# Will this change to a Trainium2 kernel pass its check?

The kernel runs 3 model parts in a row (ast, sdxl, stablelm) on the 8 cores of one Trainium2 chip. It is written with Tile and Bass and kept as a source tree under src/, which a build step joins into one file. The check builds it, runs it in the instruction-level simulator with the race detector on, and compares the outputs with a reference. The source before the change passes.

## The change

~~~diff
--- a/src/ast/attention.py
+++ b/src/ast/attention.py
@@ -9,9 +9,9 @@
 from src.common.shapes import CORES, PART, even_pieces
 from src.common.units import Attention, Unit
 def follow(env, i, cols):
-    columns = Gathered(env, f"a{i}.1", cfg.COLS)
+    columns = Gathered(env, f"a{i}.1", cfg.COLS, cfg.GATHER_WAVES)
     at = i * cfg.COLS
-    return Follow(env, env.tile("a.x")[:], env.tile(f"a{i}.n1")[:], "work0", cfg.EPS, columns.mine, columns.half, lambda k: cols.col("g_a", at + k), lambda k: cols.col("b_a", at + k))
+    return Follow(env, env.tile("a.x")[:], env.tile(f"a{i}.n1")[:], "work0", cfg.EPS, columns.mine, columns.size, lambda k: cols.col("g_a", at + k), lambda k: cols.col("b_a", at + k))
 def first(env, cols):
     ahead, x = follow(env, 0, cols), env.tile("a.x")
     with Section(env, "a0_norm") as s:
@@ -21,16 +21,16 @@
             ahead.added(at, size, s.do("dve", env.nc.vector.tensor_copy, x[:, here], env.tile("a.xin")[:, here]))
         ahead.end()
 def gather(env, i):
-    Gathered(env, f"a{i}.1", cfg.COLS).send()
+    Gathered(env, f"a{i}.1", cfg.COLS, cfg.GATHER_WAVES).send()
 def attend(env, i, cols):
-    source, weight = Gathered(env, f"a{i}.1", cfg.COLS), env.tile(f"a{i}.wqkv")
+    source, weight = Gathered(env, f"a{i}.1", cfg.COLS, cfg.GATHER_WAVES), env.tile(f"a{i}.wqkv")
     outs = [env.tile(f"a{i}.mu{u}") for u in range(3)]
     with Section(env, f"a{i}_attention") as s:
         banks = Banks(env)
         s.warm(banks.flat(3), cfg.WARM)
         made, columns = {}, [slice(j * PART, (j + 1) * PART) for j in range(3)]
         jobs = [Job(weight, columns[j], bank, lambda token, j=j: made.update({j: token})) for j, bank in enumerate((4, 6, 2))]
-        products.run(s, banks, source.group, jobs, products.halves(cfg.COLS), begun=env.stream.signal)
+        products.run(s, banks, source.group, jobs, source.rounds(), begun=env.stream.signal)
         keys = [qkv.key(s, banks, 4, part, slot, made[0], cols.col("b_k", i, part)) for slot, part in enumerate((LOW, HIGH))]
         queries = [qkv.query(s, banks, 6, part, unit, half, made[1], cols.col("b_q", i, part)) for unit, part, half in ((0, LOW, 0), (1, LOW, 1), (2, HIGH, None))]
         banks.release(4, 2, *keys)
@@ -38,8 +38,8 @@
         units = [Unit(u, slot, outs[u], (queries[u],), (keys[slot],), ()) for u, slot in enumerate((0, 0, 1))]
         work = Attention(s, banks, units)
         work.ahead(0, 0)
-        ready = qkv.value(s, banks, 2, PART, slice(0, 2), made[2], env.tile("vt0"), 7, cols.col("b_v", i))
-        work.ahead(0, 1, 2)
+        ready = qkv.value(s, banks, 2, PART, slice(0, 2), made[2], env.tile("vt0"), (6, 7), cols.col("b_v", i), lambda: work.ahead(0, 1))
+        work.ahead(0, 2)
         for unit in units:
             unit.ready_v = ready
         work.run()
--- a/src/ast/config.py
+++ b/src/ast/config.py
@@ -5,6 +5,7 @@
 WHOLE = 1
 HIDDEN = 3072 // CORES // PART
 WARM, WARM_UP, WARM_OUT, WARM_NORM, WARM_SUM = 18, 24, 6, 10, 8
+GATHER_WAVES = 3
 EPS = "eps5"
 PAIR, ALL = ("core_a", "core_b"), ("core_a", "core_b", "hbm")
 SHARDING = {
--- a/src/ast/mlp.py
+++ b/src/ast/mlp.py
@@ -9,13 +9,13 @@
 from src.common.shapes import PART
 from src.common.shares import Shares
 def follow(env, i, cols):
-    columns = Gathered(env, f"a{i}.2", cfg.COLS)
+    columns = Gathered(env, f"a{i}.2", cfg.COLS, cfg.GATHER_WAVES)
     at = i * cfg.COLS
-    return Follow(env, env.tile("a.x")[:], env.tile(f"a{i}.n2")[:], "work1", cfg.EPS, columns.mine, columns.half, lambda k: cols.col("g_m", at + k), lambda k: cols.col("b_m", at + k))
+    return Follow(env, env.tile("a.x")[:], env.tile(f"a{i}.n2")[:], "work1", cfg.EPS, columns.mine, columns.size, lambda k: cols.col("g_m", at + k), lambda k: cols.col("b_m", at + k))
 def gather(env, i):
-    Gathered(env, f"a{i}.2", cfg.COLS).send()
+    Gathered(env, f"a{i}.2", cfg.COLS, cfg.GATHER_WAVES).send()
 def forward(env, i, cols):
-    source, shares = Gathered(env, f"a{i}.2", cfg.COLS), Shares(env, f"a{i}", WAVES)
+    source, shares = Gathered(env, f"a{i}.2", cfg.COLS, cfg.GATHER_WAVES), Shares(env, f"a{i}", WAVES)
     weight = env.tile(f"a{i}.wup")
     with Section(env, f"a{i}_mlp") as s:
         banks = Banks(env)
--- a/src/ast/plan.py
+++ b/src/ast/plan.py
@@ -5,7 +5,7 @@
 from src.common.shapes import BF16, CORES, F32, HEAD, PART, SHARD
 FIRST_COLUMNS = cfg.LAYERS * 2 * cfg.COLS
 COLUMNS = cfg.LAYERS * (2 * cfg.COLS + 3 + cfg.HIDDEN)
-WAVES = (3, 3)
+WAVES = (3, 2, 1)
 def layer(i):
     a = f"a{i}"
     before, early = (("setup", "setup"), ("a0.sum", "a0.mnorm"))[i]
@@ -17,12 +17,12 @@
         Buffer(f"{a}.wup", [PART, cfg.COLS, cfg.HIDDEN * PART], BF16, mlp, f"{a}.up"),
         Buffer(f"{a}.wdown", [PART, cfg.HIDDEN, cfg.WIDTH], BF16, mlp, f"{a}.up"),
         Buffer(f"{a}.n1", [SHARD, cfg.WIDTH], BF16, before, f"{a}.norm"),
-        *gathered.buffers(f"{a}.1", cfg.COLS, SHARD, before, f"{a}.qkv", early),
+        *gathered.buffers(f"{a}.1", cfg.COLS, cfg.GATHER_WAVES, SHARD, before, f"{a}.qkv", early),
         *(Buffer(f"{a}.mu{u}", [HEAD, CORES, HALF], BF16, f"{a}.qkv", f"{a}.out") for u in range(2 * cfg.WHOLE + 1)),
         Buffer(f"{a}.mf", [HEAD, CORES, 2, HALF], BF16, f"{a}.qkv", f"{a}.out"),
         Buffer(f"{a}.ms", [HEAD, CORES, HALF], BF16, f"{a}.qkv", f"{a}.out"),
         Buffer(f"{a}.n2", [SHARD, cfg.WIDTH], BF16, f"{a}.out", f"{a}.mnorm"),
-        *gathered.buffers(f"{a}.2", cfg.COLS, SHARD, f"{a}.out", f"{a}.up", f"{a}.qkv"),
+        *gathered.buffers(f"{a}.2", cfg.COLS, cfg.GATHER_WAVES, SHARD, f"{a}.out", f"{a}.up", f"{a}.qkv"),
         Buffer(f"{a}.hid", [PART, cfg.HIDDEN, CORES * SHARD], BF16, f"{a}.up", f"{a}.up"),
         *shares.buffers(a, WAVES, f"{a}.mnorm", f"{a}.sum"),
     ]
--- a/src/common/follow.py
+++ b/src/common/follow.py
@@ -2,9 +2,9 @@
 from src.common.shapes import PART
 BANKS = ((4, 5), (6, 7))
 class Follow:
-    def __init__(self, env, x, normed, work, eps, columns, half, gain, bias, pick=slice(None)):
+    def __init__(self, env, x, normed, work, eps, columns, wave, gain, bias, pick=slice(None)):
         self.env, self.x, self.normed, self.work, self.eps = env, x, normed, work, eps
-        self.columns, self.half, self.gain, self.bias, self.pick = columns, half, gain, bias, pick
+        self.columns, self.wave, self.gain, self.bias, self.pick = columns, wave, gain, bias, pick
         self.rows, self.width = x.shape
     def begin(self, s, banks):
         self.s, self.norm = s, Norm(s, banks, self.env.tile(self.work), self.eps, self.rows)
@@ -15,10 +15,14 @@
     def end(self):
         self.norm.scale()
         blocks = self.normed.shape[1] // PART
-        halves = [range(at, min(at + self.half, blocks)) for at in range(0, blocks, self.half)]
-        applied = [self.apply(ks[0] * PART, (ks[-1] + 1) * PART) for ks in halves]
-        turned = [self.norm.turn(self.normed, ks, banks, needs) for ks, banks, needs in zip(halves, BANKS, applied)]
-        for ks, banks, (places, tokens) in zip(halves, BANKS, turned):
+        waves = [range(at, at + self.wave) for at in range(0, blocks, self.wave)]
+        applied = {}
+        for i, ks in enumerate(waves):
+            for j in (i, i + 1):
+                if j < len(waves) and j not in applied:
+                    applied[j] = self.apply(waves[j][0] * PART, (waves[j][-1] + 1) * PART)
+            banks = BANKS[i % 2]
+            places, tokens = self.norm.turn(self.normed, ks, banks, applied[i])
             self.norm.spread(ks, places, tokens, banks, self.columns, self.gain, self.bias, self.pick)
 class FollowRounded(Follow):
     def __init__(self, env, x, y, *rest, **more):
--- a/src/common/gathered.py
+++ b/src/common/gathered.py
@@ -1,28 +1,31 @@
 from src.common.arena import Buffer
 from src.common.shapes import BF16, CORES, PART
 GROUP = 4
-def buffers(tag, cols, sent, first, last, free):
-    half = [PART, cols // 2, sent]
+def buffers(tag, cols, waves, sent, first, last, free):
+    size = cols // waves
     return [
         b
-        for i in (0, 1)
+        for i in range(waves)
         for b in (
-            Buffer(f"{tag}.hs{i}", half, BF16, first, last),
-            Buffer(f"{tag}.h{i}", [PART, CORES, cols // 2, sent], BF16, free, last),
+            Buffer(f"{tag}.hs{i}", [PART, size, sent], BF16, first, last),
+            Buffer(f"{tag}.h{i}", [PART, CORES, size, sent], BF16, free, last),
         )
     ]
 class Gathered:
-    def __init__(self, env, tag, cols):
-        self.env, self.half = env, cols // 2
-        self.sent = [env.tile(f"{tag}.hs{i}") for i in (0, 1)]
-        self.every = [env.tile(f"{tag}.h{i}") for i in (0, 1)]
+    def __init__(self, env, tag, cols, waves):
+        self.env, self.size, self.waves = env, cols // waves, waves
+        assert self.size * waves == cols
+        self.sent = [env.tile(f"{tag}.hs{i}") for i in range(waves)]
+        self.every = [env.tile(f"{tag}.h{i}") for i in range(waves)]
     def mine(self, k):
-        return self.sent[k // self.half][:, k % self.half, :]
+        return self.sent[k // self.size][:, k % self.size, :]
     def send(self):
         flat = "p r k t -> p r (k t)", "p k t -> p (k t)"
         self.env.exchange.gather([(dst[:].rearrange(flat[0]), src[:].rearrange(flat[1])) for dst, src in zip(self.every, self.sent)])
+    def rounds(self):
+        return [range(at, at + self.size) for at in range(0, self.size * self.waves, self.size)]
     def tokens(self, k, cores, t=slice(None)):
-        return self.every[k // self.half][:, cores, k % self.half, t]
+        return self.every[k // self.size][:, cores, k % self.size, t]
     def group(self, k, i):
         return self.tokens(k, slice(i * GROUP, (i + 1) * GROUP))
 
--- a/src/common/mlp.py
+++ b/src/common/mlp.py
@@ -23,7 +23,7 @@
         return done
 def up(s, banks, source, depth, jobs):
     for first in range(0, len(jobs), len(PAIRS)):
-        rounds = [range(depth)] if first else products.halves(depth)
+        rounds = [range(depth)] if first else source.rounds()
         products.run(s, banks, source.group, jobs[first : first + len(PAIRS)], rounds, begun=None if first else s.env.stream.signal)
 def down(s, banks, hidden, weight, depth, shares, turn):
     env = s.env
--- a/src/common/products.py
+++ b/src/common/products.py
@@ -22,8 +22,6 @@
                     other()
             if last:
                 job.done(made)
-def halves(depth):
-    return [range(depth // 2), range(depth // 2, depth)]
 def pair(banks, bank, rows):
     return banks.view(bank, 2)[rows, :, :PIECE]
 def wide(ap):
--- a/src/common/qkv.py
+++ b/src/common/qkv.py
@@ -17,18 +17,19 @@
     if bias is None:
         return s.do("dve", env.nc.vector.tensor_scalar_mul, out, src, SCALE, needs=(made,))
     return s.do("dve", env.nc.vector.tensor_scalar, out=out, in0=src, scalar1=bias, scalar2=SCALE, op0=ALU.add, op1=ALU.mult, needs=(made,))
-def value(s, banks, bank, rows, slots, made, vt, spare, bias=None):
+def value(s, banks, bank, rows, slots, made, vt, spare, bias=None, between=lambda: None):
     env, half = s.env, TOKENS // PART // 2
     flat = evacuate(s, wide(vt[:rows, :]), pair(banks, bank, slice(0, rows)), bias, made)
     banks.release(bank, 2, flat)
-    out = banks.flat(spare)[:, : half * rows].rearrange("p (b n) -> p b n", n=rows)
+    between()
     tokens = []
-    for i in (0, 1):
+    for i, bank in enumerate(spare):
+        out = banks.flat(bank)[:, : half * rows].rearrange("p (b n) -> p b n", n=rows)
         for b in range(half):
             at = (i * half + b) * PART
-            turned = s.matmul(out[:, b, :], vt[:rows, at : at + PART], env.tile("ident")[:rows, :rows], needs=(flat, *banks.needs(spare)), mark=b == half - 1)
+            turned = s.matmul(out[:, b, :], vt[:rows, at : at + PART], env.tile("ident")[:rows, :rows], needs=(flat, *banks.needs(bank)), mark=b == half - 1)
         dst = env.tile("v")[:, i * half : (i + 1) * half, slots, :HEAD]
         tokens.append(s.do("act", env.nc.scalar.copy, dst, out.rearrange("p b (n e) -> p b n e", e=HEAD), needs=(turned,)))
-        banks.release(spare, 1, tokens[-1])
+        banks.release(bank, 1, tokens[-1])
     return tokens
 
--- a/src/common/rows.py
+++ b/src/common/rows.py
@@ -8,9 +8,10 @@
         follow.begin(s, banks)
         outs = [banks.flat(i)[:SHARD, :size] for i, (_, size) in enumerate(cuts)]
         s.warm(banks.flat(0), warm[0])
-        first = [(env.tile("ones")[:1, :SHARD], bias), *early]
         for out, (at, size) in zip(outs, cuts):
-            s.accumulate(out, [(lhs, rows[:, at : at + size]) for lhs, rows in first], stop=False, mark=False)
+            s.matmul(out, env.tile("ones")[:1, :SHARD], bias[:, at : at + size], stop=False)
+        for out, (at, size) in zip(outs, cuts):
+            s.accumulate(out, [(lhs, rows[:, at : at + size]) for lhs, rows in early], start=False, stop=False, mark=False)
         for out, (at, size) in zip(outs, cuts):
             made = s.accumulate(out, [(lhs, rows[:, at : at + size]) for lhs, rows in late], start=False)
             here = x[:, at : at + size]
--- a/src/common/units.py
+++ b/src/common/units.py
@@ -2,7 +2,7 @@
 from src.common.heads import HALF, UNIT
 from src.common.shapes import ACT, ALU, AXIS, BF16, F32, HEAD, PART, TOKENS
 BUFS = 2
-WARM = 8
+WARM = 4
 BLOCKS, CUTS = TOKENS // PART, UNIT // PART
 def buffers(first, last):
     return [
--- a/src/sdxl/attention.py
+++ b/src/sdxl/attention.py
@@ -10,12 +10,12 @@
 from src.sdxl import config as cfg, cross
 UNIT_SLOTS = (0, 0, 1, 1, 2)
 def follow(env, cols, before):
-    columns, (x, y) = Gathered(env, "s.1", cfg.COLS), before
-    return FollowRounded(env, x, y, env.tile("s.n1")[:], "work0", cfg.EPS, columns.mine, columns.half, lambda k: cols.col("g_a", k), lambda k: cols.col("b_a", k))
+    columns, (x, y) = Gathered(env, "s.1", cfg.COLS, cfg.GATHER_WAVES), before
+    return FollowRounded(env, x, y, env.tile("s.n1")[:], "work0", cfg.EPS, columns.mine, columns.size, lambda k: cols.col("g_a", k), lambda k: cols.col("b_a", k))
 def gather(env):
-    Gathered(env, "s.1", cfg.COLS).send()
+    Gathered(env, "s.1", cfg.COLS, cfg.GATHER_WAVES).send()
 def attend(env):
-    source, weight = Gathered(env, "s.1", cfg.COLS), env.tile("s.wqkv")
+    source, weight = Gathered(env, "s.1", cfg.COLS, cfg.GATHER_WAVES), env.tile("s.wqkv")
     outs = [env.tile(f"s.mu{u}") for u in range(len(UNIT_SLOTS))]
     with Section(env, "s_attention") as s:
         banks = Banks(env)
@@ -23,7 +23,7 @@
         made = {}
         def job(j, bank, rows=PART):
             return Job(weight, slice(j * PART, j * PART + rows), bank, lambda token: made.update({j: token}))
-        products.run(s, banks, source.group, [job(0, 4), job(1, 6), job(2, 2)], products.halves(cfg.COLS), begun=env.stream.signal)
+        products.run(s, banks, source.group, [job(0, 4), job(1, 6), job(2, 2)], source.rounds(), begun=env.stream.signal)
         keys = [qkv.key(s, banks, bank, part, slot, made[j]) for slot, (j, bank, part) in enumerate(((0, 4, LOW), (0, 4, HIGH), (2, 2, LOW)))]
         places = ((1, 6, LOW, 0), (1, 6, LOW, 1), (1, 6, HIGH, 0), (1, 6, HIGH, 1), (2, 2, HIGH, None))
         queries = [qkv.query(s, banks, bank, part, unit, half, made[j]) for unit, (j, bank, part, half) in enumerate(places)]
@@ -34,8 +34,8 @@
         work = Attention(s, banks, units)
         beside = iter([lambda b=b: work.ahead(0, b) for b in range(3)])
         products.run(s, banks, source.group, [job(4, 6, HEAD), job(3, 4)], [range(cfg.COLS)], beside=beside)
-        ready = qkv.value(s, banks, 6, HEAD, slice(2, 3), made[4], env.tile("vt1"), 7)
-        ready += qkv.value(s, banks, 4, PART, slice(0, 2), made[3], env.tile("vt0"), 7)
+        ready = qkv.value(s, banks, 6, HEAD, slice(2, 3), made[4], env.tile("vt1"), (7, 7))
+        ready += qkv.value(s, banks, 4, PART, slice(0, 2), made[3], env.tile("vt0"), (7, 7))
         for unit in units:
             unit.ready_v = ready
         work.run()
--- a/src/sdxl/config.py
+++ b/src/sdxl/config.py
@@ -7,6 +7,7 @@
 MINE = (WHOLE + 1) * HEAD
 HIDDEN = 5120 // CORES // PART
 WARM, WARM_UP, WARM_OUT, WARM_NORM, WARM_SUM = 18, 24, 6, 10, 8
+GATHER_WAVES = 5
 EPS = "eps5"
 PAIR, ALL = ("core_a", "core_b"), ("core_a", "core_b", "hbm")
 SHARDING = {
--- a/src/sdxl/mlp.py
+++ b/src/sdxl/mlp.py
@@ -9,12 +9,12 @@
 from src.sdxl import config as cfg
 from src.sdxl.plan import WAVES
 def follow(env, cols):
-    columns = Gathered(env, "s.2", cfg.COLS)
-    return Follow(env, env.tile("s.x")[:], env.tile("s.n2")[:], "work0", cfg.EPS, columns.mine, columns.half, lambda k: cols.col("g_m", k), lambda k: cols.col("b_m", k))
+    columns = Gathered(env, "s.2", cfg.COLS, cfg.GATHER_WAVES)
+    return Follow(env, env.tile("s.x")[:], env.tile("s.n2")[:], "work0", cfg.EPS, columns.mine, columns.size, lambda k: cols.col("g_m", k), lambda k: cols.col("b_m", k))
 def gather(env):
-    Gathered(env, "s.2", cfg.COLS).send()
+    Gathered(env, "s.2", cfg.COLS, cfg.GATHER_WAVES).send()
 def forward(env, cols):
-    source, shares = Gathered(env, "s.2", cfg.COLS), Shares(env, "s", WAVES)
+    source, shares = Gathered(env, "s.2", cfg.COLS, cfg.GATHER_WAVES), Shares(env, "s", WAVES)
     gate, lin = env.tile("s.wgate"), env.tile("s.wup")
     with Section(env, "s_mlp") as s:
         banks = Banks(env)
--- a/src/sdxl/plan.py
+++ b/src/sdxl/plan.py
@@ -4,7 +4,7 @@
 from src.common.shapes import BF16, CORES, F32, HEAD, PART, SHARD
 from src.sdxl import config as cfg
 COLUMNS = 6 * cfg.COLS + 2 * cfg.HIDDEN
-WAVES = (5, 5)
+WAVES = (4, 3, 2, 1)
 SLOTS = cfg.WHOLE + 1
 def memory():
     return [
@@ -19,7 +19,7 @@
 def cross():
     pairs = cfg.WIDTH // PART
     return [
-        Buffer("s.wcq", [PART, cfg.COLS, cfg.WIDTH], BF16, "s.qkv", "s.cross"),
+        Buffer("s.wcq", [PART, cfg.COLS, cfg.WIDTH], BF16, "a1.up", "s.cross"),
         Buffer("s.wco", [PART, cfg.COLS, cfg.WIDTH], BF16, "s.qkv", "s.cout"),
         Buffer("s.cn", [SHARD, cfg.WIDTH], BF16, "s.out", "s.cross"),
         Buffer("s.ch", [PART, cfg.COLS, SHARD], BF16, "s.out", "s.cross"),
@@ -38,21 +38,21 @@
         *cross(),
         Buffer("s.x", [SHARD, cfg.WIDTH], F32, "s.norm", "s.sum"),
         Buffer("s.wqkv", [PART, cfg.COLS, 3 * cfg.MINE], BF16, "a1.qkv", "s.qkv"),
-        Buffer("s.wof", [PART, CORES, cfg.WIDTH], BF16, "s.qkv", "s.out"),
-        Buffer("s.wos", [HEAD, CORES // 2, cfg.WIDTH], BF16, "s.qkv", "s.out"),
+        Buffer("s.wof", [PART, CORES, cfg.WIDTH], BF16, "a1.qkv", "s.out"),
+        Buffer("s.wos", [HEAD, CORES // 2, cfg.WIDTH], BF16, "a1.qkv", "s.out"),
         Buffer("s.wgate", [PART, cfg.COLS, cfg.HIDDEN * PART], BF16, "s.attn", "s.up"),
         Buffer("s.wup", [PART, cfg.COLS, cfg.HIDDEN * PART], BF16, "s.attn", "s.up"),
         Buffer("s.wdown", [PART, cfg.HIDDEN, cfg.WIDTH], BF16, "s.attn", "s.up"),
         Buffer("s.n1", [SHARD, cfg.WIDTH], BF16, "a1.sum", "s.norm"),
-        *gathered.buffers("s.1", cfg.COLS, SHARD, "a1.sum", "s.qkv", "a1.mnorm"),
+        *gathered.buffers("s.1", cfg.COLS, cfg.GATHER_WAVES, SHARD, "a1.sum", "s.qkv", "a1.mnorm"),
         *(Buffer(f"s.mu{u}", [HEAD, CORES, HALF], BF16, "s.qkv", "s.out") for u in range(2 * cfg.WHOLE + 1)),
         Buffer("s.mf", [PART, CORES, 2, HALF], BF16, "s.attn", "s.out"),
         Buffer("s.ms", [HEAD, CORES, HALF], BF16, "s.attn", "s.out"),
         Buffer("s.n2", [SHARD, cfg.WIDTH], BF16, "s.cout", "s.mnorm"),
-        *gathered.buffers("s.2", cfg.COLS, SHARD, "s.cout", "s.up", "s.cross"),
+        *gathered.buffers("s.2", cfg.COLS, cfg.GATHER_WAVES, SHARD, "s.cout", "s.up", "s.cross"),
         Buffer("s.hid", [PART, cfg.HIDDEN, CORES * SHARD], BF16, "s.up", "s.up"),
         *shares.buffers("s", WAVES, "s.mnorm", "s.sum"),
         Buffer("y1", [SHARD, cfg.WIDTH], BF16, "s.sum", "s.publish"),
-        Buffer("y1.all", [SHARD, CORES, cfg.WIDTH], BF16, "s.up", "l.out"),
+        Buffer("y1.all", [SHARD, CORES, cfg.WIDTH], BF16, "s.sum", "l.out"),
     ]
 
--- a/src/stablelm/attention.py
+++ b/src/stablelm/attention.py
@@ -8,18 +8,18 @@
 from src.stablelm.plan import EARLIEST, MEETINGS, ROWS
 from src.stablelm.project import BLOCKS, Projection
 def follow(env, cols, before):
-    columns, (x, y) = Gathered(env, "l", cfg.COLS), before
+    columns, (x, y) = Gathered(env, "l", cfg.COLS, cfg.GATHER_WAVES), before
     gain, bias = (lambda k: cols.col("g_a", k)), (lambda k: cols.col("b_a", k))
-    return FollowRounded(env, x, y, env.tile("l.n")[:], "work1", cfg.EPS, columns.mine, columns.half, gain, bias, slice(1, SHARD, 2))
+    return FollowRounded(env, x, y, env.tile("l.n")[:], "work1", cfg.EPS, columns.mine, columns.size, gain, bias, slice(1, SHARD, 2))
 def gather(env):
-    Gathered(env, "l", cfg.COLS).send()
+    Gathered(env, "l", cfg.COLS, cfg.GATHER_WAVES).send()
 def attend(env, cols):
     mixed = [env.tile(f"l.m{j}") for j in range(BLOCKS)]
     outs = [mixed[i // 2][i % 2 * HEAD : (i % 2 + 1) * HEAD, :] for i in range(cfg.HEADS)]
     with Section(env, "l_attention") as s:
         banks = Banks(env)
         s.warm(banks.flat(0), cfg.WARM)
-        work = Projection(s, banks, cols, Gathered(env, "l", cfg.COLS))
+        work = Projection(s, banks, cols, Gathered(env, "l", cfg.COLS, cfg.GATHER_WAVES))
         work.products()
         heads = Heads(s, banks, work.ready, outs)
         heads.run()
--- a/src/stablelm/config.py
+++ b/src/stablelm/config.py
@@ -7,6 +7,7 @@
 MINE = HEADS * HEAD
 TURNED = 16
 WARM = 16
+GATHER_WAVES = 4
 EPS = "eps6"
 ALL = ("core_a", "core_b", "hbm")
 SHARDING = {
--- a/src/stablelm/plan.py
+++ b/src/stablelm/plan.py
@@ -26,7 +26,7 @@
         *columns.buffers("l", COLUMNS, "l.vectors", "l.vectors", "l.qkv"),
         *tables(),
         Buffer("l.n", [SHARD, cfg.WIDTH], BF16, "s.sum", "l.norm"),
-        *gathered.buffers("l", cfg.COLS, cfg.SENT, "s.sum", "l.qkv", "s.mnorm"),
+        *gathered.buffers("l", cfg.COLS, cfg.GATHER_WAVES, cfg.SENT, "s.sum", "l.qkv", "s.down"),
         Buffer("l.wqkv", [PART, cfg.COLS, 3 * cfg.MINE], BF16, "s.up", "l.qkv"),
         Buffer("l.wo", [PART, cfg.COLS, cfg.MINE], BF16, "s.up", "l.out"),
         *(Buffer(f"l.flat{i}", [PART, cfg.TOKENS], BF16, "l.qkv", "l.qkv") for i in range(4)),
~~~

## Review

The diff lowers WARM in src/common/units.py and moves block 1 of the work.ahead calls of src/ast/attention.py into a callback inside qkv.value, whose transposes now use banks 6 and 7. Which banks do ahead, warm and run of Attention write, and what do they wait on?

~~~text
$ cat -n src/common/units.py | sed -n '1,80p'
1	from src.common.arena import Buffer
2	from src.common.heads import HALF, UNIT
3	from src.common.shapes import ACT, ALU, AXIS, BF16, F32, HEAD, PART, TOKENS
4	BUFS = 2
5	WARM = 8
6	BLOCKS, CUTS = TOKENS // PART, UNIT // PART
7	def buffers(first, last):
8	    return [
9	        b
10	        for i in range(BUFS)
11	        for b in (
12	            Buffer(f"weights{i}", [PART, BLOCKS, UNIT], BF16, first, last),
13	            Buffer(f"rinv{i}", [HEAD, UNIT], F32, first, last),
14	            Buffer(f"neg{i}", [PART, 8], BF16, first, last),
15	        )
16	    ]
17	class Unit:
18	    def __init__(self, unit, slot, out, ready_q, ready_k, ready_v):
19	        self.unit, self.slot, self.out, self.ready_q, self.ready_k, self.ready_v = unit, slot, out, ready_q, ready_k, ready_v
20	class Attention:
21	    def __init__(self, s, banks, units):
22	        self.s, self.env, self.banks, self.units = s, s.env, banks, units
23	        self.row, self.weighed, self.summed, self.mixed = {}, {}, {}, {}
24	    def work(self, name, i):
25	        return self.env.tile(f"{name}{i % BUFS}")
26	    def score(self, i, b):
27	        s, u, half, bank = self.s, self.units[i], TOKENS // 2, (CUTS * i + b) % 2 * 2
28	        q, k, out = self.env.tile("q")[:, u.unit, b * PART : (b + 1) * PART], self.env.tile("k")[:, u.slot, :], self.banks.view(bank, 2)[:, :, :half]
29	        needs = (*u.ready_q, *u.ready_k, *self.banks.needs(bank, 2))
30	        for h in (0, 1):
31	            made = s.matmul(out[:, h, :], q, k[:, h * half : (h + 1) * half], needs=needs, mark=h == 1)
32	        least = self.work("neg", i)[:, b : b + 1]
33	        self.least = s.do("dve", self.env.nc.vector.tensor_reduce, out=least, in_=out, axis=AXIS.XY, op=ALU.max, negate=True, needs=(made,))
34	        self.banks.release(bank, 2, self.least)
35	    def turn(self, i):
36	        s, env, bank = self.s, self.env, 7
37	        neg, row = self.work("neg", i), self.banks.flat(bank)[:1, :UNIT]
38	        needs = (self.least, *self.banks.needs(bank))
39	        for b in range(CUTS):
40	            turned = s.matmul(row[:, b * PART : (b + 1) * PART], neg[:, b : b + 1], env.tile("ident")[:], needs=needs, mark=b == CUTS - 1)
41	        self.row[i] = s.do("dve", env.nc.vector.tensor_copy, env.tile("q")[HEAD : HEAD + 1, self.units[i].unit, :], row, needs=(turned,))
42	        self.banks.release(bank, 1, self.row[i])
43	    def weigh(self, i, j):
44	        s, u, bank = self.s, self.units[i], 4
45	        out, k = self.banks.view(bank, 2)[:, :, :UNIT], self.env.tile("k")[:, u.slot, :]
46	        for n in (0, 1):
47	            at = (2 * j + n) * PART
48	            made = s.matmul(out[:, n, :], k[:, at : at + PART], self.env.tile("q")[:, u.unit, :], needs=(self.row[i], *self.banks.needs(bank, 2)), mark=n == 1)
49	        token = s.do("act", self.env.nc.scalar.activation, self.work("weights", i)[:, 2 * j : 2 * j + 2, :], out, ACT.Exp, needs=(made, self.summed.get(i - BUFS)))
50	        self.weighed[i, j] = token
51	        self.banks.release(bank, 2, token)
52	    def sum(self, i, j):
53	        s, u, bank = self.s, self.units[i], 6
54	        out, v, weights = self.banks.flat(bank)[:, :UNIT], self.env.tile("v"), self.work("weights", i)
55	        pairs = [(v[:, b, u.slot, :], weights[:, b, :]) for b in (2 * j, 2 * j + 1)]
56	        needs = (self.weighed[i, j], *u.ready_v, *(self.banks.needs(bank) if j == 0 else ()))
57	        self.summed[i] = s.accumulate(out, pairs, needs, j == 0, 2 * j + 2 == BLOCKS, 2 * j + 2 == BLOCKS)
58	    def log(self, i):
59	        sums, needs = self.banks.flat(6)[HEAD:, :UNIT], (self.summed[i], self.mixed.get(i - BUFS))
60	        self.logs = self.s.do("act", self.env.nc.scalar.activation, self.work("rinv", i)[:], sums, ACT.Ln, needs=needs)
61	    def invert(self, i):
62	        rinv = self.work("rinv", i)[:]
63	        self.inverse = self.s.do("act", self.env.nc.scalar.activation, rinv, rinv, ACT.Exp, scale=-1.0, needs=(self.logs,))
64	    def divide(self, i):
65	        s, by_core, bank = self.s, "p (s t) -> p s t", 6
66	        sums, inverse = (ap.rearrange(by_core, t=HALF) for ap in (self.banks.flat(bank)[:HEAD, :UNIT], self.work("rinv", i)[:]))
67	        out = self.units[i].out
68	        self.mixed[i] = s.do("dve", self.env.nc.vector.tensor_tensor, out=out[:], in0=sums, in1=inverse, op=ALU.mult, needs=(self.inverse,))
69	        self.banks.release(bank, 1, self.mixed[i], self.inverse)
70	    def ahead(self, i, *blocks):
71	        if i < len(self.units):
72	            for b in blocks:
73	                self.score(i, b)
74	    def run(self):
75	        n = len(self.units)
76	        self.s.warm(self.banks.flat(6), WARM)
77	        self.turn(0)
78	        self.ahead(1, 0, 1)
79	        for i in range(n):
80	            self.weigh(i, 0)
~~~

Line 76 of src/common/units.py calls s.warm(banks.flat(6), WARM) with no needs argument; turn writes bank 7 with banks.needs, score uses pairs 0 and 2. Bank 6 is now also a value transpose bank. How do warm, matmul and do of Section, imported by src/ast/attention.py, wait?

~~~text
$ cat -n src/common/section.py | sed -n '1,80p'
1	ENGINES = ("pe", "act", "dve", "pool")
2	class Token:
3	    def __init__(self, engine, value):
4	        self.engine, self.value = engine, value
5	class Semaphores:
6	    def __init__(self, env, sets=2):
7	        self.sets = [{e: env.tc.alloc_semaphore(f"section{i}_{e}") for e in ENGINES} for i in range(sets)]
8	        self.turn = 0
9	    def take(self):
10	        self.turn += 1
11	        return self.sets[self.turn % len(self.sets)]
12	class Section:
13	    def __init__(self, env, name):
14	        self.env, self.name, self.sems = env, name, env.semaphores.take()
15	        nc = env.nc
16	        self.queues = {"pe": nc.tensor, "act": nc.scalar, "dve": nc.vector, "pool": nc.gpsimd}
17	        self.count, self.seen, self.tiles = dict.fromkeys(ENGINES, 0), {}, {}
18	        self.last = {e: {} for e in ENGINES}
19	        self.open = {e: set() for e in ENGINES}
20	    def __enter__(self):
21	        self.done = {}
22	        self.body = self.env.tc.tile_critical(name=self.name, done=self.done)
23	        self.body.__enter__()
24	        return self
25	    def __exit__(self, *error):
26	        assert error[0] or not any(self.open.values()), f"{self.name}: the last matmul does not count"
27	        for engine in ENGINES:
28	            for name, value in self.last[engine].items():
29	                self.done.setdefault((self.sems[engine], value), []).append(self.tiles[name][:])
30	            if self.count[engine]:
31	                self.done.setdefault((self.sems[engine], self.count[engine]), [])
32	        return self.body.__exit__(*error)
33	    def need(self, engine, *tokens):
34	        for token in tokens:
35	            if token is not None and self.seen.get((engine, token.engine), 0) < token.value:
36	                self.queues[engine].wait_ge(self.sems[token.engine], token.value)
37	                self.seen[engine, token.engine] = token.value
38	    def touch(self, engine, aps):
39	        for ap in aps:
40	            name = getattr(getattr(ap, "tensor", None), "name", None)
41	            if name in self.env.arena.by_tensor:
42	                self.tiles[name] = self.env.arena.by_tensor[name]
43	                self.open[engine].add(name)
44	    def mark(self, engine, instruction):
45	        instruction.then_inc(self.sems[engine], 1)
46	        self.count[engine] += 1
47	        for name in self.open[engine]:
48	            self.last[engine][name] = self.count[engine]
49	        self.open[engine].clear()
50	        return Token(engine, self.count[engine])
51	    def do(self, engine, call, *args, needs=(), **kwargs):
52	        if engine == "pool" and self.count[engine]:
53	            needs = (*needs, Token(engine, self.count[engine]))
54	        self.need(engine, *needs)
55	        self.touch(engine, (*args, *kwargs.values()))
56	        return self.mark(engine, call(*args, **kwargs))
57	    def matmul(self, out, lhs, rhs, start=True, stop=True, needs=(), mark=False):
58	        self.need("pe", *needs)
59	        self.touch("pe", (out, lhs, rhs))
60	        instruction = self.env.nc.tensor.matmul(out, lhsT=lhs, rhs=rhs, start=start, stop=stop)
61	        return self.mark("pe", instruction) if mark else None
62	    def accumulate(self, out, pairs, needs=(), start=True, stop=True, mark=True):
63	        last, token = len(pairs) - 1, None
64	        for i, (lhs, rhs) in enumerate(pairs):
65	            token = self.matmul(out, lhs, rhs, start and i == 0, stop and i == last, needs if i == 0 else (), mark and i == last)
66	        return token
67	    def warm(self, out, count):
68	        zeros = self.env.tile("zeros")
69	        for i in range(count):
70	            self.matmul(out, zeros[:, : out.shape[0]], zeros[:, : out.shape[1]], mark=i == count - 1)
~~~

Section.warm passes no needs. Hazards: warm on bank 6 against the act copy of value; Follow reusing banks 4 to 7; arena bytes; exchange counts with more waves; leftover halves names. From the hunk of src/common/qkv.py: which engines evacuate banks 6 and 7 before value, and what do the transposes wait on?

~~~text
$ cat -n src/common/qkv.py | sed -n '1,36p'
1	from src.common.gathered import GROUP
2	from src.common.heads import HALF, SCALE
3	from src.common.products import pair, wide
4	from src.common.shapes import ACT, ALU, HEAD, PART, SHARD, TOKENS
5	def key(s, banks, bank, rows, slot, made, bias=None):
6	    out = wide(s.env.tile("k")[:HEAD, slot, :])
7	    return evacuate(s, out, pair(banks, bank, rows), bias, made)
8	def evacuate(s, out, src, bias, *needs):
9	    if bias is None:
10	        return s.do("act", s.env.nc.scalar.copy, out, src, needs=needs)
11	    return s.do("act", s.env.nc.scalar.activation, out, src, ACT.Identity, bias=bias, needs=needs)
12	def query(s, banks, bank, rows, unit, half, made, bias=None):
13	    env = s.env
14	    out = env.tile("q")[:HEAD, unit, :].rearrange("p (g r t) -> p g r t", r=GROUP, t=HALF)
15	    src = pair(banks, bank, rows).rearrange("p g (r t) -> p g r t", t=SHARD)
16	    src = env.columns(src, env.odd * HALF, HALF) if half is None else src[..., half * HALF : (half + 1) * HALF]
17	    if bias is None:
18	        return s.do("dve", env.nc.vector.tensor_scalar_mul, out, src, SCALE, needs=(made,))
19	    return s.do("dve", env.nc.vector.tensor_scalar, out=out, in0=src, scalar1=bias, scalar2=SCALE, op0=ALU.add, op1=ALU.mult, needs=(made,))
20	def value(s, banks, bank, rows, slots, made, vt, spare, bias=None):
21	    env, half = s.env, TOKENS // PART // 2
22	    flat = evacuate(s, wide(vt[:rows, :]), pair(banks, bank, slice(0, rows)), bias, made)
23	    banks.release(bank, 2, flat)
24	    out = banks.flat(spare)[:, : half * rows].rearrange("p (b n) -> p b n", n=rows)
25	    tokens = []
26	    for i in (0, 1):
27	        for b in range(half):
28	            at = (i * half + b) * PART
29	            turned = s.matmul(out[:, b, :], vt[:rows, at : at + PART], env.tile("ident")[:rows, :rows], needs=(flat, *banks.needs(spare)), mark=b == half - 1)
30	        dst = env.tile("v")[:, i * half : (i + 1) * half, slots, :HEAD]
31	        tokens.append(s.do("act", env.nc.scalar.copy, dst, out.rearrange("p b (n e) -> p b n e", e=HEAD), needs=(turned,)))
32	        banks.release(spare, 1, tokens[-1])
33	    return tokens
~~~

From the diff's removed names halves and half, and its Banks and norm calls: which lines still use a removed name, and where are needs, release, turn and spread defined?

~~~text
$ grep -rnE 'halves|\.half\b|Gathered\(|Follow(Rounded)?\(|def (needs|release|flat|view|turn|spread|gather|needed|rounds)\b|gather\(|WAVES' src
src/sdxl/cross.py:19:    return Follow(env, env.tile("s.x")[:], env.tile("s.cn")[:], "work1", cfg.EPS, lambda k: columns[:, k, :], cfg.COLS // 2, lambda k: cols.col("g_c", k), lambda k: cols.col("b_c", k))
src/sdxl/layer.py:16:        "s.norm": lambda: (attention.gather(env), enter(env, env.tile("y0"))),
src/sdxl/layer.py:22:        "s.mnorm": lambda: mlp.gather(env),
src/sdxl/layer.py:34:    env.exchange.gather([(every[:], env.tile("y1")[:])])
src/sdxl/mlp.py:10:from src.sdxl.plan import WAVES
src/sdxl/mlp.py:12:    columns = Gathered(env, "s.2", cfg.COLS)
src/sdxl/mlp.py:13:    return Follow(env, env.tile("s.x")[:], env.tile("s.n2")[:], "work0", cfg.EPS, columns.mine, columns.half, lambda k: cols.col("g_m", k), lambda k: cols.col("b_m", k))
src/sdxl/mlp.py:14:def gather(env):
src/sdxl/mlp.py:15:    Gathered(env, "s.2", cfg.COLS).send()
src/sdxl/mlp.py:17:    source, shares = Gathered(env, "s.2", cfg.COLS), Shares(env, "s", WAVES)
src/sdxl/mlp.py:31:    Shares(env, "s", WAVES).send()
src/sdxl/mlp.py:33:    Shares(env, "s", WAVES).add(env.tile("s.x")[:], env.tile("s.bdown")[:], follow, warm=(cfg.WARM_SUM, cfg.WARM_NORM))
src/sdxl/plan.py:7:WAVES = (5, 5)
src/sdxl/plan.py:54:        *shares.buffers("s", WAVES, "s.mnorm", "s.sum"),
src/sdxl/memory.py:26:    env.exchange.gather([(keys[:].rearrange(flat[1]), k[:].rearrange(flat[0])), (vals[:].rearrange(flat[1]), v[:].rearrange(flat[0]))])
src/sdxl/attention.py:13:    columns, (x, y) = Gathered(env, "s.1", cfg.COLS), before
src/sdxl/attention.py:14:    return FollowRounded(env, x, y, env.tile("s.n1")[:], "work0", cfg.EPS, columns.mine, columns.half, lambda k: cols.col("g_a", k), lambda k: cols.col("b_a", k))
src/sdxl/attention.py:15:def gather(env):
src/sdxl/attention.py:16:    Gathered(env, "s.1", cfg.COLS).send()
src/sdxl/attention.py:18:    source, weight = Gathered(env, "s.1", cfg.COLS), env.tile("s.wqkv")
src/sdxl/attention.py:26:        products.run(s, banks, source.group, [job(0, 4), job(1, 6), job(2, 2)], products.halves(cfg.COLS), begun=env.stream.signal)
src/common/products.py:25:def halves(depth):
src/common/norm.py:27:    def turn(self, normed, ks, banks, needs):
src/common/norm.py:37:    def spread(self, ks, places, tokens, banks, out, gain, bias, pick):
src/common/units.py:35:    def turn(self, i):
src/common/banks.py:8:    def view(self, bank, count=1):
src/common/banks.py:13:    def flat(self, bank):
src/common/banks.py:15:    def needs(self, bank, count=1):
src/common/banks.py:17:    def release(self, bank, count, *tokens):
src/common/mlp.py:26:        rounds = [range(depth)] if first else products.halves(depth)
src/common/columns.py:18:    def turn(self):
src/common/gathered.py:16:        self.env, self.half = env, cols // 2
src/common/gathered.py:20:        return self.sent[k // self.half][:, k % self.half, :]
src/common/gathered.py:23:        self.env.exchange.gather([(dst[:].rearrange(flat[0]), src[:].rearrange(flat[1])) for dst, src in zip(self.every, self.sent)])
src/common/gathered.py:25:        return self.every[k // self.half][:, cores, k % self.half, t]
src/common/exchange.py:15:    def gather(self, pairs):
src/common/follow.py:7:        self.columns, self.half, self.gain, self.bias, self.pick = columns, half, gain, bias, pick
src/common/follow.py:18:        halves = [range(at, min(at + self.half, blocks)) for at in range(0, blocks, self.half)]
src/common/follow.py:19:        applied = [self.apply(ks[0] * PART, (ks[-1] + 1) * PART) for ks in halves]
src/common/follow.py:20:        turned = [self.norm.turn(self.normed, ks, banks, needs) for ks, banks, needs in zip(halves, BANKS, applied)]
(69 lines in all)
~~~

Of the 69 matches the printed ones show src/sdxl/cross.py passing cfg.COLS // 2 to Follow, and norm.turn and norm.spread at lines 27 and 37 of src/common/norm.py. In qkv, value evacuates and copies on act. Does norm.turn wait for a bank's earlier reader when the new third wave reuses it?

~~~text
$ cat -n src/common/norm.py | sed -n '1,50p'
1	from src.common.shapes import ACT, ALU, PART
2	STAT = 6
3	MEAN, VAR, RSTD = 48, 49, 50
4	WORK = 64
5	class Norm:
6	    def __init__(self, s, banks, work, eps, rows):
7	        self.s, self.env, self.banks, self.work, self.eps, self.rows, self.count = s, s.env, banks, work, eps, rows, 0
8	    def one(self, column):
9	        return self.work[: self.rows, column : column + 1]
10	    def slot(self):
11	        self.count += 1
12	        return self.work[: self.rows, (self.count - 1) * STAT : self.count * STAT]
13	    def stats(self, view, *needs):
14	        self.last = self.s.do("dve", self.env.nc.vector.bn_stats, out=self.slot(), in_=view, needs=needs)
15	    def again(self, index):
16	        src = self.work[: self.rows, index * STAT : (index + 1) * STAT]
17	        self.last = self.s.do("dve", self.env.nc.vector.tensor_copy, self.slot(), src, needs=(self.last,))
18	    def scale(self):
19	        s, nc = self.s, self.env.nc
20	        stats = self.work[: self.rows, : self.count * STAT].rearrange("p (n s) -> p n s", s=STAT)
21	        both = s.do("dve", nc.vector.bn_aggr, out=self.work[: self.rows, MEAN : MEAN + 2], in_=stats, needs=(self.last,))
22	        log = s.do("act", nc.scalar.activation, self.one(RSTD), self.one(VAR), ACT.Ln, bias=self.env.tile(self.eps)[: self.rows, :], needs=(both,))
23	        self.ready = s.do("act", nc.scalar.activation, self.one(RSTD), self.one(RSTD), ACT.Exp, scale=-0.5, needs=(log,))
24	    def apply(self, out, view):
25	        nc = self.env.nc
26	        return self.s.do("dve", nc.vector.tensor_scalar, out=out, in0=view, scalar1=self.one(MEAN), scalar2=self.one(RSTD), op0=ALU.subtract, op1=ALU.mult, needs=(self.ready,))
27	    def turn(self, normed, ks, banks, needs):
28	        ident, places, tokens = self.env.tile("ident"), {}, [None, None]
29	        for i, k in enumerate(ks):
30	            out = self.banks.flat(banks[i % 2])[:, i // 2 * self.rows : (i // 2 + 1) * self.rows]
31	            places[k] = out
32	            last = i >= len(ks) - 2
33	            token = self.s.matmul(out, normed[:, k * PART : (k + 1) * PART], ident[: self.rows, : self.rows], needs=(*needs, *self.banks.needs(banks[i % 2])), mark=last)
34	            if last:
35	                tokens[i % 2] = token
36	        return places, tokens
37	    def spread(self, ks, places, tokens, banks, out, gain, bias, pick):
38	        s, nc, done = self.s, self.env.nc, [None, None]
39	        for i, k in enumerate(ks):
40	            src, needs = places[k][:, pick], (tokens[i % 2],)
41	            if i % 2:
42	                done[1] = s.do("act", nc.scalar.activation, out(k), src, ACT.Identity, bias=bias(k), scale=gain(k), needs=needs)
43	            else:
44	                done[0] = s.do("dve", nc.vector.tensor_scalar, out=out(k), in0=src, scalar1=gain(k), scalar2=bias(k), op0=ALU.mult, op1=ALU.add, needs=needs)
45	        for bank, token in zip(banks, done):
46	            self.banks.release(bank, 1, token)
~~~

norm.turn passes banks.needs of each bank to its transposes, and spread releases both banks, so a third wave on banks 4 and 5 waits; the release semantics are still to read. From the grep hit src/common/exchange.py:15: does the gather depend on how many pairs are sent, in semaphores, queues or counts?

~~~text
$ cat -n src/common/exchange.py | sed -n '1,75p'
1	from src.common.shapes import CORES
2	EVERYONE = [list(range(CORES))]
3	class Exchange:
4	    def __init__(self, env):
5	        self.env = env
6	    def send(self, waves, kind, pattern):
7	        tc = self.env.tc
8	        targets = [dst for wave in waves for dst, _ in wave]
9	        with tc.collective(replica_groups=EVERYONE, shared_outs=targets, sems=len(waves)) as group:
10	            for arrived, wave in zip(group.sems, waves):
11	                count = 0
12	                for dst, src in wave:
13	                    count += group.remote_dma_broadcast_einops(dst, src, remote_sem=arrived, **{kind: pattern})
14	                group.wait_inc(arrived, count, acquire=[dst for dst, _ in wave])
15	    def gather(self, pairs):
16	        self.send([[pair] for pair in pairs], "repeat", "R p f -> S p R f")
17	    def swap(self, waves):
18	        self.send(waves, "rearrange", "R p S f -> S p R f")
~~~

Each gather or swap opens tc.collective with sems equal to its number of waves, so a gather asks for 3, 4 or 5 semaphores where two halves asked for 2; each wave waits on its own. Does the library limit the sems of a collective, or the pool they come from?

~~~text
$ grep -rnE 'def collective\b|sems: int|sems\b.*(>|<|max|assert)|MAX_.*SEM|collective_sem|class .*Collective|len\(.*sems' lib/concourse
(library or docs, not printed)
~~~

The grep pointed to lib/concourse/tile_rust.pyi lines 484 to 551: a constructor's collective count defaults to 8; that the kernel's five waves fit its own setting is likely, not shown. From the grep hits at src/common/banks.py 8 to 17: what do flat, needs and release do, and does flat or needs itself make any engine wait?

~~~text
$ cat -n src/common/banks.py | sed -n '1,30p'
1	from src.common.shapes import F32, PART
2	TILES = ((0, 2), (2, 2), (4, 2), (6, 2))
3	COLUMNS = 512
4	class Banks:
5	    def __init__(self, env):
6	        self.tiles = [(first, count, env.arena.banks(first, [PART, count, COLUMNS], F32)) for first, count in TILES]
7	        self.free = [()] * 8
8	    def view(self, bank, count=1):
9	        for first, n, tile in self.tiles:
10	            if first <= bank and bank + count <= first + n:
11	                return tile[:, bank - first : bank - first + count, :]
12	        raise AssertionError((bank, count))
13	    def flat(self, bank):
14	        return self.view(bank)[:, 0, :]
15	    def needs(self, bank, count=1):
16	        return [token for i in range(bank, bank + count) for token in self.free[i]]
17	    def release(self, bank, count, *tokens):
18	        for i in range(bank, bank + count):
19	            self.free[i] = tokens
~~~

flat and needs only return a view and tokens and release only records, so line 76's warm gets no wait from them. From the hunk of src/ast/attention.py: which calls stand between qkv.value and work.run, which bank releases precede them, and does any put a PE wait on act after the copies?

~~~text
$ cat -n src/ast/attention.py | sed -n '22,60p'
22	        ahead.end()
23	def gather(env, i):
24	    Gathered(env, f"a{i}.1", cfg.COLS).send()
25	def attend(env, i, cols):
26	    source, weight = Gathered(env, f"a{i}.1", cfg.COLS), env.tile(f"a{i}.wqkv")
27	    outs = [env.tile(f"a{i}.mu{u}") for u in range(3)]
28	    with Section(env, f"a{i}_attention") as s:
29	        banks = Banks(env)
30	        s.warm(banks.flat(3), cfg.WARM)
31	        made, columns = {}, [slice(j * PART, (j + 1) * PART) for j in range(3)]
32	        jobs = [Job(weight, columns[j], bank, lambda token, j=j: made.update({j: token})) for j, bank in enumerate((4, 6, 2))]
33	        products.run(s, banks, source.group, jobs, products.halves(cfg.COLS), begun=env.stream.signal)
34	        keys = [qkv.key(s, banks, 4, part, slot, made[0], cols.col("b_k", i, part)) for slot, part in enumerate((LOW, HIGH))]
35	        queries = [qkv.query(s, banks, 6, part, unit, half, made[1], cols.col("b_q", i, part)) for unit, part, half in ((0, LOW, 0), (1, LOW, 1), (2, HIGH, None))]
36	        banks.release(4, 2, *keys)
37	        banks.release(6, 2, *queries)
38	        units = [Unit(u, slot, outs[u], (queries[u],), (keys[slot],), ()) for u, slot in enumerate((0, 0, 1))]
39	        work = Attention(s, banks, units)
40	        work.ahead(0, 0)
41	        ready = qkv.value(s, banks, 2, PART, slice(0, 2), made[2], env.tile("vt0"), 7, cols.col("b_v", i))
42	        work.ahead(0, 1, 2)
43	        for unit in units:
44	            unit.ready_v = ready
45	        work.run()
46	def send(env, i):
47	    outs = [env.tile(f"a{i}.mu{u}") for u in range(3)]
48	    whole, middle = env.tile(f"a{i}.mf"), env.tile(f"a{i}.ms")
49	    env.exchange.swap([[(whole[:, :, h, :], outs[h][:]) for h in (0, 1)], [(middle[:], outs[2][:])]])
50	def out(env, i, cols):
51	    heads.clear_maxima(env)
52	    whole = env.tile(f"a{i}.mf")[:].rearrange("e r h t -> e r (h t)")
53	    middle = env.tile(f"a{i}.ms")[:].rearrange("e (j h) t -> e j (h t)", h=2)
54	    wof, wos = env.tile(f"a{i}.wof"), env.tile(f"a{i}.wos")
55	    early = [(whole[:, r, :], wof[:, r, :]) for r in range(CORES)]
56	    late = [(middle[:, j, :], wos[:, j, :]) for j in range(CORES // 2)]
57	    rows.project(env, f"a{i}_out", env.tile("a.x")[:], early, late, env.tile("a.bo")[:, i, :], mlp.follow(env, i, cols), warm=(cfg.WARM_OUT, cfg.WARM_NORM))
~~~

Between line 41 and line 45 of src/ast/attention.py stand ahead and unit assignments; score's printed needs after the copies are dve or earlier act tokens, so the warm stays uncovered. From the diff's Buffer import of src/common/arena.py: how are changed lifetimes such as s.wof, s.wcq and the l gather placed, and what limit refuses them?

~~~text
$ cat -n src/common/arena.py | sed -n '1,70p'
1	from src.common.shapes import F32
2	ALIGN = 64
3	class Buffer:
4	    def __init__(self, name, shape, dtype, first, last):
5	        self.name, self.shape, self.dtype = name, shape, dtype
6	        self.first, self.last = first, last
7	        size = 4 if dtype == F32 else 2
8	        for n in shape[1:]:
9	            size *= n
10	        self.bytes = -(-size // ALIGN) * ALIGN
11	        self.offset = None
12	def place(buffers, stages):
13	    number = {s: i for i, s in enumerate(stages)}
14	    spans = {b.name: (number[b.first], number[b.last]) for b in buffers}
15	    done, top = [], 0
16	    for b in sorted(buffers, key=lambda b: (spans[b.name][0] - spans[b.name][1], -b.bytes)):
17	        lo, hi = spans[b.name]
18	        busy = sorted((o.offset, o.offset + o.bytes) for o in done if spans[o.name][0] <= hi and lo <= spans[o.name][1])
19	        at = 0
20	        for start, end in busy:
21	            if at + b.bytes <= start:
22	                break
23	            at = max(at, end)
24	        b.offset = at
25	        done.append(b)
26	        top = max(top, at + b.bytes)
27	    return top
28	class Arena:
29	    def __init__(self, tc, stack, buffers, stages, limit):
30	        used = place(buffers, stages)
31	        assert used <= limit, f"SBUF plan takes {used} of {limit} bytes per partition"
32	        self.used, self.buffers, self.live = used, {b.name: b for b in buffers}, {}
33	        assert len(self.buffers) == len(buffers)
34	        self.by_tensor, self.turn = {}, dict.fromkeys(GROUPS, 0)
35	        self.pool = stack.enter_context(tc.sbuf_pool(name="arena", bufs=1))
36	        self.psum_pool = stack.enter_context(tc.psum_pool(name="banks", bufs=1))
37	    def known(self, tile):
38	        self.by_tensor[tile[:].tensor.name] = tile
39	        return tile
40	    def tile(self, name):
41	        if name not in self.live:
42	            b = self.buffers[name]
43	            self.live[name] = self.known(self.pool.tile(b.shape, b.dtype, name=name.replace(".", "_"), offset=b.offset))
44	        return self.live[name]
45	    def banks(self, first, shape, dtype=F32):
46	        return self.known(self.psum_pool.tile(shape, dtype, name=f"bank{first}", offset=first * BANK_BYTES))
47	    def psum(self, group, shape, dtype=F32):
48	        firsts = GROUPS[group]
49	        self.turn[group] += 1
50	        return self.banks(firsts[self.turn[group] % len(firsts)], shape, dtype)
51	BANK_BYTES = 2048
52	GROUPS = {"wide": (0, 2), "one": (4, 5, 6, 7)}
~~~

place in src/common/arena.py keeps buffers whose stage spans meet apart, line 31 refuses a plan above limit, and number[...] demands known stages. From that: does a stage s.down exist, as the stablelm hunk needs, and what is the limit?

~~~text
$ grep -rnE 's\.down|Arena\(|\bstages\b|STAGES|collective_sem_count|\.used\b|limit\b|race_detector|TileContext\(' src
src/main.py:13:from src.schedule import FIRST, LAST, STAGES
src/main.py:38:        env.arena = Arena(tc, stack, all_buffers(), STAGES, SBUF_BYTES)
src/main.py:44:            **ast_layer.stages(env, lambda: sdxl_layer.first_norm(env, s_cols)),
src/main.py:45:            **sdxl_layer.stages(env, s_cols, lambda: stablelm_layer.first_norm(env, l_cols)),
src/main.py:46:            **stablelm_layer.stages(env, l_cols),
src/sdxl/layer.py:12:def stages(env, cols, next_norm):
src/sdxl/layer.py:24:        "s.down": lambda: mlp.send(env),
src/schedule.py:1:STAGES = (
src/schedule.py:4:    + ["s.norm", "s.qkv", "s.attn", "s.out", "a.publish", "s.cross", "s.cout", "s.mnorm", "s.up", "s.down", "s.sum"]
src/schedule.py:7:FIRST, LAST = STAGES[0], STAGES[-1]
src/schedule.py:9:    assert set(work) == set(STAGES), set(work) ^ set(STAGES)
src/schedule.py:10:    for stage in STAGES:
src/common/arena.py:12:def place(buffers, stages):
src/common/arena.py:13:    number = {s: i for i, s in enumerate(stages)}
src/common/arena.py:29:    def __init__(self, tc, stack, buffers, stages, limit):
src/common/arena.py:30:        used = place(buffers, stages)
src/common/arena.py:31:        assert used <= limit, f"SBUF plan takes {used} of {limit} bytes per partition"
src/common/arena.py:32:        self.used, self.buffers, self.live = used, {b.name: b for b in buffers}, {}
src/common/columns.py:10:        self.env, self.tag, self.count, self.at, self.used = env, tag, count, {}, 0
src/common/columns.py:13:        self.at[name] = self.used
src/common/columns.py:16:            self.queue.dma_start(out=self.env.tile(f"{self.tag}.rows")[self.used : self.used + rows, start : start + view.shape[1]], in_=view)
src/common/columns.py:17:        self.used += rows
src/common/columns.py:20:        assert self.used == self.count, (self.tag, self.used)
src/ast/layer.py:5:    parts = (("wqkv", weights.qkv), ("wof", weights.out), ("wup", weights.up), ("wdown", weights.down))
src/ast/layer.py:7:def stages(env, next_norm):
src/stablelm/layer.py:6:def stages(env, cols):
~~~

Stage s.down is in src/schedule.py line 4 and src/main.py line 38 passes SBUF_BYTES; no used total was printed, so memory stays open. From the hunks giving products.run three or five rounds: does run in src/common/products.py handle more than two, with begun signalled once?

~~~text
$ cat -n src/common/products.py | sed -n '1,35p'
1	import itertools
2	from src.common.gathered import GROUP
3	from src.common.shapes import SHARD
4	PIECE = GROUP * SHARD
5	class Job:
6	    def __init__(self, weight, cols, bank, done):
7	        self.weight, self.cols, self.bank, self.done = weight, cols, bank, done
8	        self.rows = cols.stop - cols.start
9	def run(s, banks, moving, jobs, rounds, ready=lambda k: (), beside=iter(()), begun=None):
10	    for part in rounds:
11	        last = part is rounds[-1]
12	        for job in jobs:
13	            for i in (0, 1):
14	                out = banks.flat(job.bank + i)[: job.rows, :PIECE]
15	                for k in part:
16	                    begin, end = part is rounds[0] and k == part[0], last and k == part[-1]
17	                    needs = (*ready(k), *(banks.needs(job.bank + i) if begin else ()))
18	                    made = s.matmul(out, job.weight[:, k, job.cols], moving(k, i), begin, end, needs, end and i == 1)
19	                    if begun and last:
20	                        begun = begun()
21	                for other in itertools.islice(beside, 1):
22	                    other()
23	            if last:
24	                job.done(made)
25	def halves(depth):
26	    return [range(depth // 2), range(depth // 2, depth)]
27	def pair(banks, bank, rows):
28	    return banks.view(bank, 2)[rows, :, :PIECE]
29	def wide(ap):
30	    return ap.rearrange("p (i n) -> p i n", n=PIECE)
~~~

products.run takes any number of rounds, and begun is replaced by its own call's result, whose value was not read. The warm on bank 6 is the hazard that fires on the lines read; SBUF size, shares waves and collective limits stay open. Does the check report the bank 6 race?

## Verdict

1. The diff moves half of the value transposes in the ast attention from bank 7 to bank 6, at src/common/qkv.py 26-32. The copy of bank 6 to tile v runs on act.
2. Before, the queries at line 35 of src/ast/attention.py read bank 6 on dve, and line 37 released it with their tokens. score waits for queries[0], then for the dve token of score(0, 0), issued after all three queries on dve. Bank 6 was thus free when src/common/units.py line 76 warmed it.
3. Now act order is two keys, flat as token 3, the bank 6 copy as token 4, the bank 7 copy as token 5. PE waits for flat before the transposes; score(0, 2) then waits only for the dve token of score(0, 0). Neither covers token 4.
4. src/common/section.py 67-70 passes no needs in warm, and banks.flat adds none. The release of bank 6 is consulted only in sum, after the warm; turn's wait for bank 7 also follows it. PE can overwrite bank 6 while act reads it: a data race.
5. sdxl keeps spare (7, 7), so its bank 6 has no such copy.
6. Closed: norm.turn and release guard reused Follow banks; products.run accepts more rounds; stage s.down exists; each gather wave has its own semaphore.
7. Open: the SBUF total against SBUF_BYTES, the collective limit, the Shares waves. These weigh less than step 4.

Forecast: data race.

## The check

~~~text
tile_stack_ast_sdxl_stablelm.py: 46 modules, 1763 lines
E   concourse.bass_interp.WorkerRaceCondition: Worker process crashed during simulation: 1 (exit code 1), 2 (exit code 1), 3 (exit code 1), 4 (exit code 1), 5 (exit code 1), 6 (exit code 1), 7 (exit code 1), 8 (exit code 1)
E   Worker 1 raised bass_rust.PsumBankConflict: PSUM bank conflict (core 0): PE WRITE(bank6_250) and the earlier Activation READ(bank6_250) both use PSUM bank 6, partitions 0-31, and nothing orders them: the earlier instruction is Activation instruction #9 and engine PE is only synchronized with Activation instructions through #8. Two engines may not access one 2048-byte PSUM bank within the same 32-partition quadrant at the same time, reads included and whether or not their bytes overlap (here partitions 0-127 on Activation and 0-127 on PE): the bank is one single-ported RAM per partition and the hardware does not arbitrate. On trn2 the NEFF runs to completion and NRT reports TRAINIUM_NC_ERROR_TYPE_PSUM_COLLISION (NRT_EXEC_COMPLETED_WITH_ERR, code 1004), a colliding read can return corrupted data and a colliding Activation or DVE write is mostly dropped; measured for every pairing of a PE write, an Activation read or write and a DVE read or write in one block, clean across quadrants and across banks. Order the two with a semaphore wait, or put them on different banks. (neuron-cc's s
E   Prior Instruction I-334 : ACT TensorCopy wait:S[section0_pe]>=7 out=[dt.bfloat16@v_110_set:[[3072, 128], [512, 3], [128, 2], [1, 64]]] in=[dt.float32@bank6_250_set:[[1024, 128], [1, 384]]]  update:S[section0_act]++1 layer=timed_kernel/a0.qkv
E   Current Instruction I-345 :  PE Matmult out=[dt.float32@bank6_250_set:[[1024, 128], [1, 512]]] in=[dt.bfloat16@zeros_124_set:[[512, 128], [1, 512]], dt.bfloat16@zeros_124_set:[[512, 128], [1, 128]]] start_tensor_calc=True stop_tensor_calc=True tile_size=(128, 128) tile_position=(0, 0)  layer=timed_kernel/a0.qkv
E   Prior READ AP: PhysicalAccessPattern(ap=[[1024, 128], [1, 384]], offset=0, dtype=dt.float32, dynamic_ap_info=None, memref='bank6_250', memsetref='bank6_250_set', shape_register=None, bass_ap=None)
E   Current WRITE AP: PhysicalAccessPattern(ap=[[1024, 128], [1, 512]], offset=0, dtype=dt.float32, dynamic_ap_info=None, memref='bank6_250', memsetref='bank6_250_set', shape_register=None, bass_ap=None)
E   Prior Instruction Traceback:
E     File "test_sim_stack_ast_sdxl_stablelm.py", line 1161, in test_tile_stack_ast_sdxl_stablelm
E       _rtest()
E     File "test_sim_stack_ast_sdxl_stablelm.py", line 867, in test_tile_stack_ast_sdxl_stablelm
E       _ret = tile_stack_ast_sdxl_stablelm_kernel(tc, ins, outs)
E     File "src/main.py:48, in tile_stack_ast_sdxl_stablelm_kernel
E       schedule__run(env, work, [*ast_layer__loads(env), *sdxl_layer__loads(env), *stablelm_layer__loads(env)])
E     File "src/schedule.py:13, in schedule__run
E       work[stage]()
E     File "src/ast/layer.py:18, in <lambda>
E       work[f"a{i}.{name}"] = lambda i=i, stage=stage: stage(env, i, cols)
E     File "src/ast/attention.py:41, in ast_attention__attend
E       ready = common_qkv__value(s, banks, 2, common_shapes__PART, slice(0, 2), made[2], env.tile("vt0"), (6, 7), cols.col("b_v", i), lambda: work.ahead(0, 1))
E     File "src/common/qkv.py:32, in common_qkv__value
E       tokens.append(s.do("act", env.nc.scalar.copy, dst, out.rearrange("p b (n e) -> p b n e", e=common_shapes__HEAD), needs=(turned,)))
E     File "src/common/section.py:56, in do
E       return self.mark(engine, call(*args, **kwargs))
E   Current Instruction Traceback:
E     File "test_sim_stack_ast_sdxl_stablelm.py", line 1161, in test_tile_stack_ast_sdxl_stablelm
E       _rtest()
E     File "test_sim_stack_ast_sdxl_stablelm.py", line 867, in test_tile_stack_ast_sdxl_stablelm
E       _ret = tile_stack_ast_sdxl_stablelm_kernel(tc, ins, outs)
E     File "src/main.py:48, in tile_stack_ast_sdxl_stablelm_kernel
E       schedule__run(env, work, [*ast_layer__loads(env), *sdxl_layer__loads(env), *stablelm_layer__loads(env)])
E     File "src/schedule.py:13, in schedule__run
E       work[stage]()
E     File "src/ast/layer.py:18, in <lambda>
E       work[f"a{i}.{name}"] = lambda i=i, stage=stage: stage(env, i, cols)
E     File "src/ast/attention.py:45, in ast_attention__attend
E       work.run()
E     File "src/common/units.py:76, in run
E       self.s.warm(self.banks.flat(6), common_units__WARM)
E     File "src/common/section.py:70, in warm
E       self.matmul(out, zeros[:, : out.shape[0]], zeros[:, : out.shape[1]], mark=i == count - 1)
E     File "src/common/section.py:60, in matmul
E       instruction = self.env.nc.tensor.matmul(out, lhsT=lhs, rhs=rhs, start=start, stop=stop)
E   (The other workers' errors are in this exception's `raised`, and on stderr.)
1 failed
~~~

## Finding the cause

The message confirms it: the warm of src/common/units.py line 76 hits bank 6 with PE synchronized with act through #8 and the copy being #9. A wait on banks.needs(6) before the warm suggests itself. Which places build Attention, warm a bank, or release bank 6, so that this wait meets recorded tokens there too?

~~~text
$ grep -rnE 'Attention\(|\.warm\(|release\(6|\.need\(|units import' src
src/sdxl/mlp.py:21:        s.warm(banks.flat(0), cfg.WARM_UP)
src/sdxl/attention.py:9:from src.common.units import Attention, Unit
src/sdxl/attention.py:22:        s.warm(banks.flat(3), cfg.WARM)
src/sdxl/attention.py:31:        banks.release(6, 2, queries[3])
src/sdxl/attention.py:34:        work = Attention(s, banks, units)
src/common/section.py:54:        self.need(engine, *needs)
src/common/section.py:58:        self.need("pe", *needs)
src/common/units.py:76:        self.s.warm(self.banks.flat(6), WARM)
src/common/shares.py:37:            s.warm(banks.flat(0), warm[0])
src/common/shares.py:53:            s.warm(banks.flat(7), warm[1])
src/common/rows.py:10:        s.warm(banks.flat(0), warm[0])
src/common/rows.py:19:        s.warm(banks.flat(7), warm[1])
src/ast/mlp.py:22:        s.warm(banks.flat(0), cfg.WARM_UP)
src/ast/attention.py:10:from src.common.units import Attention, Unit
src/ast/attention.py:30:        s.warm(banks.flat(3), cfg.WARM)
src/ast/attention.py:37:        banks.release(6, 2, *queries)
src/ast/attention.py:39:        work = Attention(s, banks, units)
src/stablelm/causal.py:59:        self.banks.release(6 + i % 2, 1, self.mixed[i], inverse)
src/stablelm/attention.py:21:        s.warm(banks.flat(0), cfg.WARM)
~~~

Attention is built in src/ast/attention.py and src/sdxl/attention.py; src/common/shares.py line 53 also warms bank 7 unguarded, and the change gives Shares three and four waves. Could that file hold a second fault: do its banks or counts depend on the number of waves, and does Follow run after the warm?

~~~text
$ cat -n src/common/shares.py | sed -n '1,60p'
1	from src.common.arena import Buffer
2	from src.common.banks import Banks
3	from src.common.section import Section
4	from src.common.shapes import ALU, BF16, CORES, PART, SHARD
5	PER_BANK = 4
6	def buffers(tag, waves, first, last):
7	    return [
8	        b
9	        for i, n in enumerate(waves)
10	        for b in (
11	            Buffer(f"{tag}.part{i}", [PART, CORES, n, SHARD], BF16, first, last),
12	            Buffer(f"{tag}.shares{i}", [PART, CORES * n * SHARD], BF16, first, last),
13	        )
14	    ]
15	class Shares:
16	    def __init__(self, env, tag, waves):
17	        self.env, self.tag, self.waves = env, tag, waves
18	        self.parts = [env.tile(f"{tag}.part{i}") for i in range(len(waves))]
19	        self.shares = [env.tile(f"{tag}.shares{i}") for i in range(len(waves))]
20	    def part(self, c):
21	        for tile, n in zip(self.parts, self.waves):
22	            if c < n:
23	                return tile[:, :, c, :]
24	            c -= n
25	    def wave(self, c):
26	        return next(i for i in range(len(self.waves)) if c < sum(self.waves[: i + 1]))
27	    def send(self):
28	        flat, waves = "p s c t -> p s (c t)", []
29	        for dst, src in zip(self.shares, self.parts):
30	            waves.append([(dst[:].rearrange("p (s f) -> p s f", s=CORES), src[:].rearrange(flat))])
31	        self.env.exchange.swap(waves)
32	    def add(self, x, bias, follow, warm):
33	        env = self.env
34	        with Section(env, f"{self.tag}_sum") as s:
35	            banks, at, bank = Banks(env), 0, 0
36	            follow.begin(s, banks)
37	            s.warm(banks.flat(0), warm[0])
38	            for tile, n in zip(self.shares, self.waves):
39	                for first in range(0, n, PER_BANK):
40	                    count = min(PER_BANK, n - first)
41	                    width = count * PART
42	                    out, here = banks.flat(bank)[:, :width], x[:, at : at + width]
43	                    s.matmul(out, env.tile("ones")[:1, :], bias[:, at : at + width], stop=False)
44	                    for j in range(count):
45	                        starts = [(r * n + first + j) * SHARD for r in (CORES - 1, *range(CORES - 1))]
46	                        pairs = [(tile[:, start : min(start + PART, tile.shape[1])], env.tile("ident")[:]) for start in starts]
47	                        for i, (lhs, rhs) in enumerate(pairs):
48	                            last = i == CORES - 1 and j == count - 1
49	                            made = s.matmul(out[: lhs.shape[1], j * PART : (j + 1) * PART], lhs, rhs, False, last, mark=last)
50	                    token = s.do("dve", env.nc.vector.tensor_tensor, out=here, in0=here, in1=out[:SHARD], op=ALU.add, needs=(made,))
51	                    follow.added(at, width, token)
52	                    at, bank = at + width, bank + 1
53	            s.warm(banks.flat(7), warm[1])
54	            follow.end()
~~~

Shares gives one bank per wave of at most four columns, so its four sdxl waves take banks 0 to 3, and its bank 7 warm precedes Follow.end; no second fault shows on those lines. The patch waits for bank 6's recorded tokens ahead of the warm. Does the ast attention then run clean?

The message names the PE warm matmul from src/common/units.py line 76 and the act copy from src/common/qkv.py line 32, both on bank 6, with PE synchronized only through act instruction #8 while the copy is #9. The change passed (6, 7) as spare in src/ast/attention.py line 41, so the first half of the value transposes now lands in bank 6 and act copies it to tile v. Among act tokens, PE had waited for none later than flat, the one before the copy; score(0, 2) then adds a dve token alone. Section.warm passes no needs, so Attention.run writes bank 6 while act may still read it. value does record the copy through banks.release, but the warm does not consult it.

~~~diff
--- a/src/common/units.py
+++ b/src/common/units.py
@@ -73,6 +73,7 @@
                 self.score(i, b)
     def run(self):
         n = len(self.units)
+        self.s.need("pe", *self.banks.needs(6))
         self.s.warm(self.banks.flat(6), WARM)
         self.turn(0)
         self.ahead(1, 0, 1)
~~~

The bank 6 conflict should vanish, since PE waits for the act copy recorded by banks.release before it warms the bank. No cycle should follow, because the copy needs only PE transposes issued earlier. The check likely passes; the later stages of the changed kernel have not been seen to run yet.

~~~text
tile_stack_ast_sdxl_stablelm.py: 46 modules, 1764 lines
Relative error of output 0 in the simulator: 3.862e-03
Relative error of output 1 in the simulator: 4.693e-03
Relative error of output 2 in the simulator: 4.713e-03
1 passed
~~~

## Why

In src/ast/attention.py the change passed (6, 7) to qkv.value, so act copied the first half of the transposed values out of bank 6 into tile v. Before Attention.run, the latest act token that PE had waited for was flat, the one before that copy; score(0, 2) added only a dve token. Section.warm passes no needs, so the warm at src/common/units.py line 76 wrote bank 6 with nothing ordering it after the copy. The run reported PsumBankConflict: the copy was act instruction #9, PE was synchronized through #8. Adding only a PE wait on banks.needs(6) before the warm made the check pass.

In these versions the bank 6 warm held where PE had waited for the bank's last reader's token or a later one from that engine, and failed where PE had not.

Read before the verdict: src/common/units.py:1-80, src/common/section.py:1-80, src/common/qkv.py:1-36, src/common/norm.py:1-50, src/common/exchange.py:1-75, src/common/banks.py:1-30, src/ast/attention.py:22-60, src/common/arena.py:1-70, src/common/products.py:1-35.
